# Will this change to a Trainium2 kernel pass its check?

The kernel runs 3 model parts in a row (f5, fnetb, gmlpl) on the 8 cores of one Trainium2 chip. It is written with Tile and Bass and kept as a source tree under src/, which a build step joins into one file. The check builds it, runs it in the instruction-level simulator with the race detector on, and compares the outputs with a reference. The source before the change passes.

## The change

~~~diff
--- a/src/common/consts.py
+++ b/src/common/consts.py
@@ -6,7 +6,7 @@
     Slot("c.zero", (128, 512), BF16, "start", "end"),
     Slot("c.turn", (128, 128), BF16, "start", "f5.qkv"),
     Slot("c.eps", (128, 2), F32, "start", "end"),
-    Slot("c.half", (2, 128), BF16, "start", "fb.down0"),
+    Slot("c.half", (2, 128), BF16, "start", "fb.mix1"),
     Slot("c.avg", (128, 128), F32, "start", "end"),
     Slot("c.dif", (128, 128), F32, "start", "end"),
 ]
--- a/src/common/pe.py
+++ b/src/common/pe.py
@@ -4,6 +4,9 @@
     for i, (lhs, rhs) in enumerate(pairs):
         done = k.nc.tensor.matmul(out, lhsT=lhs, rhs=rhs, start=start and i == 0, stop=stop and i == last)
     return done
+def seed(k, out, rows):
+    for i, x in enumerate(rows):
+        k.nc.tensor.matmul(out, lhsT=k["c.idb"][:], rhs=x, start=i == 0, stop=False)
 def transpose(k, out, in_):
     n = in_.shape[0]
     return k.nc.tensor.transpose(out, in_, k["c.idb"][:n, :n])
--- a/src/f5/hand.py
+++ b/src/f5/hand.py
@@ -1,10 +1,11 @@
 def store_next(k):
     k.exchange.store([(k.outs[0].rearrange("(j p) c -> p j c", p=128)[:, 2:6, 0:768], k["fb.x0"][:])])
-def send(k):
-    y, side, low = k["f5.y"], k["f5.side"], k["f5.low"]
-    parts = [(lambda r, j=j: side[16 * r : 16 * r + 16, j, :], y[16 * j : 16 * j + 16, 768:1024]) for j in range(4)]
-    parts += [(lambda r, j=j: low[16 * r : 16 * r + 16, j, :], y[64 + 16 * j : 80 + 16 * j, :]) for j in range(2)]
-    k.exchange.to_root([side[:], low[:]], parts)
+def send_side(k):
+    y, side = k["f5.y"], k["f5.side"]
+    k.exchange.to_root([side[:]], [(lambda r, j=j: side[16 * r : 16 * r + 16, j, :], y[16 * j : 16 * j + 16, 768:1024]) for j in range(4)])
+def send_low(k):
+    y, low = k["f5.y"], k["f5.low"]
+    k.exchange.to_root([low[:]], [(lambda r, j=j: low[16 * r : 16 * r + 16, j, :], y[64 + 16 * j : 80 + 16 * j, :]) for j in range(2)])
 def store(k):
     out = k.outs[0].rearrange("(j p) c -> p j c", p=128)
     k.exchange.store([(out[:, 2:6, 768:1024], k["f5.side"][:]), (out[:, 0:2, :], k["f5.low"][:])])
--- a/src/fnetb/ffn.py
+++ b/src/fnetb/ffn.py
@@ -1,6 +1,6 @@
 from src.common import bias
-from src.common.ctx import ACT, ALU
-from src.common.pe import accumulate, transpose
+from src.common.ctx import ACT
+from src.common.pe import accumulate, seed, transpose
 from src.fnetb.config import HALF, KD, KH, OWN, W_DOWN, W_UP
 CUTS = ((0, 8), (8, KH))
 def enter(k):
@@ -19,11 +19,11 @@
 def bend(k, hid, bank, cut):
     src = bank[:, 0, : OWN * (cut[1] - cut[0])].rearrange("p (m t) -> p m t", t=OWN)
     return k.tables.activate(hid[:, slice(*cut), :], src, ACT.Gelu_apprx_tanh)
-def down(k, n, hid, bank, tiles, last=KH - 1):
+def down(k, n, hid, bank, tiles, ours=False):
     for t in tiles:
         for h in range(2):
             done = k.nc.tensor.matmul(
-                bank[64 * h : 64 * h + 64, 0, :HALF], lhsT=hid[:, t, :], rhs=W_DOWN[n].view(k, t, HALF * h, HALF), start=t == 0, stop=t == last
+                bank[64 * h : 64 * h + 64, 0, :HALF], lhsT=hid[:, t, :], rhs=W_DOWN[n].view(k, t, HALF * h, HALF), start=t == 0 and not ours, stop=t == KH - 1 and not ours
             )
     return done
 def theirs(k, n):
@@ -40,7 +40,7 @@
             last = down(k, n, k["fb.hidU"], total, range(*cut))
         pipe.mark("pe", last)
     return total
-def run(k, n):
+def run(k, n, residual):
     for i, cut in enumerate(CUTS):
         bank = k.arena.bank("fb.hid", i)
         up(k, n, k["fb.x1T"], bank, cut)
@@ -50,7 +50,8 @@
         copy(out=give[:, cut], in_=total[:, 0, cut])
     k.exchange.to_partner([(k["fb.take"][:], give[:])])
     ours = k.arena.bank("fb.ours")
-    down(k, n, k["fb.hidT"], ours, range(KH), last=None)
+    seed(k, ours[:, 0, :HALF], [x[:] for x in residual])
+    down(k, n, k["fb.hidT"], ours, range(KH), ours=True)
     nc.tensor.matmul(ours[:, 0, :HALF], lhsT=k["c.idb"][:], rhs=k["fb.take"][:], start=False, stop=True)
-    nc.vector.tensor_tensor(out=k["fb.z"][:], in0=ours[:, 0, :HALF], in1=k["fb.res"][:], op=ALU.add)
+    return ours[:, 0, :HALF]
 
--- a/src/fnetb/hand.py
+++ b/src/fnetb/hand.py
@@ -5,7 +5,7 @@
         cut = slice(384 * h, 384 * h + 384)
         k.exchange.gather([(k["fb.x0"][:, :, cut], y[0:64, cut], BY_TOKEN)], i=16)
     for h in range(2):
-        k.nc.vector.tensor_copy(out=k["fb.own"][64 * h : 64 * h + 64, :], in_=y[0:64, 384 * h : 384 * h + 384])
+        k.nc.vector.tensor_copy(out=k["fb.first"][64 * h : 64 * h + 64, :], in_=y[0:64, 384 * h : 384 * h + 384])
 def again(k):
     for h in range(2):
         out = k["fb.x1"][:, :, 384 * h : 384 * h + 384]
--- a/src/fnetb/mix.py
+++ b/src/fnetb/mix.py
@@ -1,5 +1,4 @@
-from src.common.ctx import ALU
-from src.common.pe import accumulate, transpose
+from src.common.pe import accumulate, seed, transpose
 from src.fnetb.config import HALF, KD, W_COS, W_SIN
 def prepare(k):
     ps = k.arena.bank("fb.cst")[:, 0, :].rearrange("p (j c) -> p j c", c=128)
@@ -19,13 +18,15 @@
         for h in range(2):
             k.nc.tensor.matmul(
                 ps[64 * h : 64 * h + 64, :], lhsT=k["fb.ab"][:, c, 64 * s : 64 * s + 64], rhs=w.view(k, c, HALF * h, HALF),
-                start=c + s == 0, stop=c == KD - 1 and s == 1,
+                start=False, stop=c == KD - 1 and s == 1,
             )
-def run(k, n):
+def begin(k, own):
+    ps = k.arena.bank("fb.channels")[:, 0, :HALF]
+    seed(k, ps, [x[:] for x in own])
+    return ps
+def run(k, n, ps):
     for c in range(KD):
         tokens(k, n, c)
-    ps = k.arena.bank("fb.channels")[:, 0, :HALF]
     for c in range(KD):
         channels(k, ps, c)
-    return k.nc.vector.tensor_tensor(out=k["fb.z"][:], in0=ps, in1=k["fb.own"][:], op=ALU.add)
 
--- a/src/fnetb/norm.py
+++ b/src/fnetb/norm.py
@@ -1,26 +1,28 @@
 from src.common.ctx import ACT, ALU
 from src.common.norm import moments
 from src.common.pe import warm
-def run(k, name, out16, out32=None, shift=None):
-    nc, z, st = k.nc, k["fb.z"], k["fb.stat"]
-    moments(k, st[:, 6:8], st[:, 0:6].unsqueeze(1), [z[:]])
+def run(k, name, z, out16, out32=None, shift=None):
+    nc, st = k.nc, k["fb.stat"]
+    moments(k, st[:, 6:8], st[:, 0:6].unsqueeze(1), [z])
     ps = k.arena.bank("fb.moments")[:, 0, :]
     nc.tensor.matmul(ps[:, 0:2], lhsT=k["c.avg"][:], rhs=st[:, 6:8], start=True, stop=True)
     nc.tensor.matmul(ps[:, 2:3], lhsT=k["c.dif"][:], rhs=st[:, 6:7], start=True, stop=True)
     warm(k, 1.1, "fb.warm2")
-    nc.vector.tensor_copy(out=st[:, 9:11], in_=ps[:, 1:3])
-    nc.vector.scalar_tensor_tensor(
-        out=st[:, 11:12], in0=st[:, 10:11], scalar=st[:, 10:11], in1=st[:, 9:10], op0=ALU.mult, op1=ALU.add
-    )
-    k.tables.activate(st[:, 12:13], st[:, 11:12], ACT.Sqrt, bias=k["c.eps"][:, 0:1])
+    nc.scalar.activation(out=st[:, 11:12], in_=ps[:, 2:3], func=ACT.Square)
+    nc.vector.tensor_scalar(out=st[:, 10:11], in0=ps[:, 1:2], scalar1=k["c.eps"][:, 0:1], scalar2=None, op0=ALU.add)
+    k.tables.activate(st[:, 12:13], st[:, 11:12], ACT.Sqrt, bias=st[:, 10:11])
     if name[0] == "a":
         k.tables.swap(ACT.Gelu_apprx_tanh)
     xg = k["fb.xg"]
-    nc.vector.scalar_tensor_tensor(
-        out=xg[:], in0=z[:], scalar=ps[:, 0:1], in1=k[f"fb.g_{name}"][:], op0=ALU.subtract, op1=ALU.mult
-    )
+    nc.vector.scalar_tensor_tensor(out=xg[:], in0=z, scalar=ps[:, 0:1], in1=k[f"fb.g_{name}"][:], op0=ALU.subtract, op1=ALU.mult)
     nc.vector.reciprocal(out=st[:, 12:13], in_=st[:, 12:13])
     for out, add in ((out16, k[f"fb.b_{name}"][:]), (out32, shift)):
         if out is not None:
             nc.vector.scalar_tensor_tensor(out=out, in0=xg[:], scalar=st[:, 12:13], in1=add, op0=ALU.mult, op1=ALU.add)
+def split(k, name, x, high=None):
+    if high is None:
+        high = k[f"{name}h"]
+        k.nc.scalar.copy(out=high[:], in_=x[:])
+    k.nc.vector.tensor_tensor(out=k[f"{name}l"][:], in0=x[:], in1=high[:], op=ALU.subtract)
+    return high, k[f"{name}l"]
 
--- a/src/fnetb/plan.py
+++ b/src/fnetb/plan.py
@@ -5,16 +5,19 @@
     *W_SIN.slots("f5.attend", "fb.mix1"),
     Slot("fb.ct", (128, 512), BF16, "f5.attend", "f5.hand"),
     Slot("fb.cst", (128, 4, 128), BF16, "f5.down", "fb.mix1"),
-    Slot("fb.vec", (2, 10, HALF), BF16, "f5.attend", "fb.down0"),
+    Slot("fb.vec", (2, 10, HALF), BF16, "f5.attend", "fb.mix1"),
     *[Slot(f"fb.{v}_{n}", (128, HALF), BF16, "f5.proj", "fb.down1") for v in "gb" for n in NORMS],
     *W_UP[0].slots("f5.attend", "fb.up0"),
-    *W_DOWN[0].slots("f5.attend", "fb.down0", "f5.proj", (2, 3, 4, 5)),
-    *W_UP[1].slots("f5.proj", "fb.up1", "f5.up", (2,)),
+    *W_DOWN[0].slots("f5.proj", "fb.down0"),
+    *W_UP[1].slots("f5.proj", "fb.up1", "fb.mix0", (2,)),
     *W_DOWN[1].slots("fb.mix0", "fb.down1", "fb.mix1", (4, 5)),
     *[Slot(f"fb.x{n}", (128, 4, 768), BF16, first, last) for n, first, last in ((0, "f5.attend", "g.out"), (1, "f5.hand", "fb.mix1"))],
-    Slot("fb.own", (128, HALF), F32, "f5.hand", "fb.mix1"),
+    Slot("fb.first", (128, HALF), BF16, "f5.hand", "fb.mix0"),
+    Slot("fb.own", (128, HALF), F32, "fb.down0", "fb.mix1"),
+    Slot("fb.ownl", (128, HALF), BF16, "fb.down0", "fb.mix1"),
+    Slot("fb.resh", (128, HALF), BF16, "fb.mix0", "fb.down1"),
+    Slot("fb.resl", (128, HALF), BF16, "fb.mix0", "fb.down1"),
     Slot("fb.ab", (128, KD, 128), BF16, "fb.mix0", "fb.mix1"),
-    Slot("fb.z", (128, HALF), F32, "fb.mix0", "fb.down1"),
     Slot("fb.stat", (128, 16), F32, "fb.mix0", "fb.down1"),
     Slot("fb.xg", (128, HALF), F32, "fb.mix0", "fb.down1"),
     Slot("fb.xa", (128, HALF), BF16, "fb.mix0", "fb.down1"),
--- a/src/gmlpl/inner.py
+++ b/src/gmlpl/inner.py
@@ -57,17 +57,18 @@
         nc.vector.scalar_tensor_tensor(out=at, in0=k["g.total"][:], scalar=st[:, j, MEAN : MEAN + 1], in1=ps, op0=ALU.mult, op1=ALU.subtract)
         nc.vector.scalar_tensor_tensor(out=at, in0=at, scalar=st[:, j, NEG : NEG + 1], in1=k["g.rest"][:], op0=ALU.mult, op1=ALU.add)
         k.tables.activate(at, at, ACT.Gelu_apprx_tanh)
+    k.tables.swap(ACT.Sqrt)
     for j in range(2):
         nc.vector.bn_stats(out=k["g.bn"][:, j, :], in_=v[:, j, :])
     k.exchange.gather([(k["g.bns"][:], k["g.bn"][:], "R p j s -> S p j R s")])
-def other_half(k):
+def other_norm(k):
     nc, st = k.nc, k["g.stat"]
     for j in range(2):
         center(k, k["g.xn"][:, j, :], k["g.x"][:, j, :], st[:, j, MEAN : MEAN + 1], st[:, j, RS : RS + 1])
     flip(k, k["g.xn"], k["g.hT"], [nc.scalar.copy, nc.vector.tensor_copy, nc.scalar.copy])
+def other_half(k):
     for m in range(KC):
         ps = k.arena.bank("g.u", m)[:, 0, :256]
         accumulate(k, ps, [(k["g.wuf"][:, t, 128 * m : 128 * m + 128], k["g.hT"][:, t, :]) for t in range(KX)])
         k.tables.activate(k["g.uT"][:, m, :], ps, ACT.Gelu_apprx_tanh, bias=k["g.bu"][:, m : m + 1])
-    k.tables.swap(ACT.Sqrt)
 
--- a/src/gmlpl/outer.py
+++ b/src/gmlpl/outer.py
@@ -1,17 +1,18 @@
 import concourse.bass as bass
 from src.common import bias
-from src.common.ctx import ALU
+from src.common.ctx import ACT, ALU
 from src.common.norm import center, rstd
-from src.common.pe import accumulate, warm
+from src.common.pe import accumulate
 from src.gmlpl.config import KC, W_OUT, column
-def gate(k):
+def stats(k):
     nc, st = k.nc, k["g.stat"]
     for j in range(2):
         nc.vector.bn_aggr(out=st[:, j, 0:2], in_=k["g.bns"][:, j, :, :])
-    rstd(k, st[:, :, 2:3], st[:, :, 1:2], k["c.eps"][:, 1:2])
+    rstd(k, st[:, :, 2:3], st[:, :, 1:2], k["c.eps"][:, 1:2], ACT.Gelu_apprx_tanh)
     for j in range(2):
         center(k, k["g.vn"][:, j, :], k["g.v"][:, j, :], st[:, j, 0:1], st[:, j, 2:3])
-    warm(k, 1.2, "g.warm3")
+def gate(k):
+    nc = k.nc
     for m in range(KC):
         ps = k.arena.bank("g.side", m)[:, 0, :256]
         accumulate(k, ps, [(k["g.vn"][:, j, 128 * m : 128 * m + 128], k["g.wpT"][:, j, :]) for j in range(2)])
--- a/src/gmlpl/plan.py
+++ b/src/gmlpl/plan.py
@@ -1,16 +1,16 @@
 from src.common.arena import BF16, F32, Banks, Slot
 from src.gmlpl.config import CH, KC, KD, KX, N_ROWS, W_OUT, W_U, W_V
 SLOTS = [
-    *W_U.slots("fb.mix1", "fb.down1"),
-    *W_V.slots("fb.down0", "fb.mix1"),
+    *W_U.slots("fb.up1", "fb.down1"),
+    *W_V.slots("fb.mix0", "fb.mix1"),
     *W_OUT.slots("fb.down1", "g.out"),
-    Slot("g.rows", (32, 128), BF16, "f5.attend", "f5.hand"),
-    Slot("g.cols", (128, N_ROWS), F32, "f5.hand", "g.out"),
-    Slot("g.wp", (128, 2, 256), BF16, "f5.attend", "f5.hand"),
-    Slot("g.wpT", (128, 2, 256), BF16, "f5.hand", "g.out"),
-    Slot("g.ones", (128, 128), BF16, "f5.hand", "fb.mix1"),
-    Slot("g.pos", (128, 256), F32, "f5.hand", "f5.hand"),
-    Slot("g.add", (128, KC, 256), F32, "f5.hand", "g.out"),
+    Slot("g.rows", (32, 128), BF16, "f5.attend", "fb.mix1"),
+    Slot("g.cols", (128, N_ROWS), F32, "fb.mix1", "g.out"),
+    Slot("g.wp", (128, 2, 256), BF16, "f5.attend", "fb.mix1"),
+    Slot("g.wpT", (128, 2, 256), BF16, "fb.mix1", "g.out"),
+    Slot("g.ones", (128, 128), BF16, "fb.mix1", "fb.mix1"),
+    Slot("g.pos", (128, 256), F32, "fb.mix1", "fb.mix1"),
+    Slot("g.add", (128, KC, 256), F32, "fb.mix1", "g.out"),
     Slot("g.x", (128, 2, 768), BF16, "fb.down0", "g.out"),
     Slot("g.x8", (128, 2, 1024), BF16, "g.in", "g.out"),
     Slot("g.stat", (128, 2, 32), F32, "g.in", "g.out"),
@@ -39,14 +39,12 @@
 BANKS = {
     "g.wpT": Banks((6,), 1, BF16),
     "g.cols": Banks((7,)),
-    "g.add": Banks((0, 6)),
+    "g.add": Banks((0, 7)),
     "g.xT": Banks((0, 1, 2), 1, BF16),
     "g.warm": Banks((5,)),
     "g.rows": Banks((5, 6)),
     "g.v": Banks((3, 4)),
     "g.u": Banks((5, 6, 7)),
-    "g.warm2": Banks((4,)),
-    "g.warm3": Banks((7,)),
     "g.side": Banks((0, 1, 2)),
     "g.part": Banks((3, 4, 5, 6)),
     "g.sum": Banks((7,)),
--- a/src/gmlpl/position.py
+++ b/src/gmlpl/position.py
@@ -10,6 +10,7 @@
     )
 def prepare(k):
     nc, wp, wpT = k.nc, k["g.wp"], k["g.wpT"]
+    nc.vector.memset(k["g.ones"][:], 1.0)
     columns(k, k["g.cols"], k["g.rows"], N_ROWS, "g.cols")
     ps = k.arena.bank("g.wpT")[:, 0, :512].rearrange("p (s t) -> p s t", s=2)
     for t in range(2):
@@ -18,7 +19,6 @@
     nc.vector.tensor_copy(out=wpT[:], in_=ps)
 def added(k):
     nc, rows, pos = k.nc, k.arena.bank("g.add", 0)[:, 0, :256], k.arena.bank("g.add", 1)[:, 0, :256]
-    nc.vector.memset(k["g.ones"][:], 1.0)
     accumulate(k, rows, [(k["g.ones"][:], k["g.wpT"][:, s, :]) for s in range(2)])
     accumulate(k, pos, [bias.pair(k, "g.pos", 128, 0, 256)])
     nc.scalar.copy(out=k["g.pos"][:], in_=pos)
--- a/src/schedule.py
+++ b/src/schedule.py
@@ -18,7 +18,7 @@
 ORDER += [f"fb.{stage}{n}" for n in range(2) for stage in ("mix", "up", "down")] + ["g.in", "g.out", "end"]
 SLOTS = consts.SLOTS + bias.SLOTS + stream.SLOTS + plan.SLOTS + fb_plan.SLOTS + g_plan.SLOTS
 BANKS = plan.BANKS | fb_plan.BANKS | g_plan.BANKS
-TAIL = ("fb.y1T", "fb.take", "g.x", "g.bns", "fb.out", "g.parts", "g.out")
+TAIL = ("fb.y1T", "f5.low", "fb.take", "g.x", "g.bns", "fb.out", "g.parts", "g.out")
 ENGINES = {getattr(mybir.EngineType, name) for name in ("PE", "Activation", "DVE", "Pool", "SP")}
 def run(k):
     with k.tc.sbuf_pool(name="arena", bufs=1) as sbuf, k.tc.psum_pool(name="banks", bufs=1) as psum:
@@ -45,11 +45,10 @@
     g_load.small(k)
     fb_load.fourier(k)
     fb_load.up(k, 0)
-    fb_load.down(k, 0, (0, 1))
     attend.run(k)
     k.stream.pause(k.exchange.last)
-    fb_load.down(k, 0, (2, 3, 4, 5))
-    fb_load.up(k, 1, (0, 1))
+    fb_load.down(k, 0)
+    fb_load.up(k, 1, (0,))
     k.exchange.ready(*(k[name][:] for name in ("f5.g2T", "f5.take", "fb.x0")), sends=5)
     position.mask(k)
     proj.gate(k, 0)
@@ -57,51 +56,58 @@
     proj.run(k)
     ffn.run(k)
     k.stream.pause(arrived=k["f5.g2T"][0:1, 0, 0:1])
-    fb_load.up(k, 1, (2,))
+    fb_load.up(k, 1, (1,))
     fb_hand.enter(k)
     k.stream.pause(arrived=k["fb.x0"][0:1, 0, 0:1])
-    k.exchange.ready(*(k[name][:] for name in ("fb.y1T", "fb.take", "f5.side", "f5.low", "fb.x1")), sends=5)
+    k.exchange.ready(*(k[name][:] for name in ("fb.y1T", "f5.side", "fb.take", "fb.x1")), sends=5)
     fb_mix.prepare(k)
-    fb_load.spread(k, 1)
-    position.prepare(k)
-    position.added(k)
+    warm(k, 3.2, "fb.warm")
 def fnetb(k):
+    own = [k["fb.first"]]
     for n in range(2):
-        fb_mix.run(k, n)
+        z = fb_mix.begin(k, own)
+        fb_mix.run(k, n, z)
         if n == 0:
-            fb_load.down(k, 1, (0, 1, 2, 3))
-            hand.store_next(k)
+            fb_load.up(k, 1, (2,))
+            fb_load.down(k, 1, (0, 1))
+            g_load.half(k, "v")
         else:
             fb_load.down(k, 1, (4, 5))
-            g_load.half(k, "u")
-        fb_norm.run(k, f"a{n}", k["fb.xa"][:], k["fb.res"][:], k["fb.bb"][:, n, :])
+            hand.store_next(k)
+        fb_norm.run(k, f"a{n}", z, k["fb.xa"][:], k["fb.res"][:], k["fb.bb"][:, n, :])
         fb_ffn.enter(k)
-        fb_ffn.run(k, n)
-        k.stream.pause(arrived=k["fb.take"][0:1, 0:1])
+        residual = fb_norm.split(k, "fb.res", k["fb.res"])
+        hand.send_low(k) if n else hand.send_side(k)
+        k.stream.pause(arrived=k["fb.y1T"][0:1, 0, 0:1])
+        g_load.half(k, "u") if n else fb_load.down(k, 1, (2, 3))
+        z = fb_ffn.run(k, n, residual)
         if n == 0:
-            g_load.half(k, "v")
-            hand.send(k)
-            fb_norm.run(k, "b0", k["fb.x2"][:], k["fb.own"][:], k["fb.b_b0"][:])
+            fb_norm.run(k, "b0", z, k["fb.x2"][:], k["fb.own"][:], k["fb.b_b0"][:])
             fb_hand.again(k)
+            own = fb_norm.split(k, "fb.own", k["fb.own"], k["fb.x2"])
             k.stream.pause(arrived=k["fb.x1"][0:1, 0, 0:1])
-            k.exchange.ready(*(k[name][:] for name in TAIL), sends=8)
+            k.exchange.ready(*(k[name][:] for name in TAIL), sends=9)
+            position.prepare(k)
+            fb_load.spread(k, 1)
             inner.prepare_v(k)
-            warm(k, 1.5, "fb.warm")
+            position.added(k)
         else:
-            hand.store(k)
-            fb_norm.run(k, "b1", k["fb.x2"][:])
+            fb_norm.run(k, "b1", z, k["fb.x2"][:])
             fb_hand.leave(k)
             k.stream.pause(arrived=k["g.x"][0:1, 0, 0:1])
             g_load.out(k)
             inner.prepare_u(k)
-            warm(k, 1.5, "g.warm")
+            warm(k, 2.0, "g.warm")
 def gmlpl(k):
     inner.gate_half(k)
     fb_hand.send(k)
     k.stream.pause(arrived=k["g.bns"][0:1, 0, 0, 0:1].bitcast(BF16))
     fb_hand.store(k)
+    hand.store(k)
+    inner.other_norm(k)
+    outer.residual(k)
+    outer.stats(k)
     inner.other_half(k)
-    outer.residual(k)
     outer.gate(k)
     outer.project(k)
     outer.finish(k)
~~~

## Review

Nothing has been read yet. The change moves slots, splits one send to the root into two, and folds residual additions into matmul banks. First question: in what order does src/schedule.py run the stages, and how does it build TAIL and the ready sends?

~~~text
$ cat -n src/schedule.py | sed -n '1,80p'
1	from concourse import mybir
2	from src.common import bias, consts, pipeline, stream
3	from src.common.arena import BF16, Arena, BankRing
4	from src.common.exchange import Exchange
5	from src.common.pe import warm
6	from src.common.tables import Tables
7	from src.f5 import attend, ffn, front, hand, load, plan, proj, qkv
8	from src.fnetb import ffn as fb_ffn
9	from src.fnetb import hand as fb_hand
10	from src.fnetb import load as fb_load
11	from src.fnetb import mix as fb_mix
12	from src.fnetb import norm as fb_norm
13	from src.fnetb import plan as fb_plan
14	from src.gmlpl import inner, outer, position
15	from src.gmlpl import load as g_load
16	from src.gmlpl import plan as g_plan
17	ORDER = ["start", "f5.front", "f5.qkv", "f5.attend", "f5.proj", "f5.up", "f5.down", "f5.hand"]
18	ORDER += [f"fb.{stage}{n}" for n in range(2) for stage in ("mix", "up", "down")] + ["g.in", "g.out", "end"]
19	SLOTS = consts.SLOTS + bias.SLOTS + stream.SLOTS + plan.SLOTS + fb_plan.SLOTS + g_plan.SLOTS
20	BANKS = plan.BANKS | fb_plan.BANKS | g_plan.BANKS
21	TAIL = ("fb.y1T", "fb.take", "g.x", "g.bns", "fb.out", "g.parts", "g.out")
22	ENGINES = {getattr(mybir.EngineType, name) for name in ("PE", "Activation", "DVE", "Pool", "SP")}
23	def run(k):
24	    with k.tc.sbuf_pool(name="arena", bufs=1) as sbuf, k.tc.psum_pool(name="banks", bufs=1) as psum:
25	        k.arena = Arena(sbuf, psum, SLOTS, BANKS, ORDER)
26	        k.exchange, k.stream, k.tables, k.pipe = Exchange(k.tc), stream.Stream(k), Tables(k), pipeline.Pipeline(k)
27	        with k.tc.manual_schedule(engines=ENGINES):
28	            f5(k)
29	            fnetb(k)
30	            gmlpl(k)
31	def f5(k):
32	    consts.identity(k)
33	    load.first(k)
34	    k.exchange.ready(k["f5.modrows"][:])
35	    bias.clear(k)
36	    front.run(k)
37	    load.second(k)
38	    qkv.run(k, BankRing(k.arena, "f5.ring"))
39	    load.biases(k)
40	    load.small(k)
41	    fb_load.biases(k)
42	    g_load.biases(k)
43	    fb_load.rows(k)
44	    fb_load.vectors(k)
45	    g_load.small(k)
46	    fb_load.fourier(k)
47	    fb_load.up(k, 0)
48	    fb_load.down(k, 0, (0, 1))
49	    attend.run(k)
50	    k.stream.pause(k.exchange.last)
51	    fb_load.down(k, 0, (2, 3, 4, 5))
52	    fb_load.up(k, 1, (0, 1))
53	    k.exchange.ready(*(k[name][:] for name in ("f5.g2T", "f5.take", "fb.x0")), sends=5)
54	    position.mask(k)
55	    proj.gate(k, 0)
56	    fb_load.spread(k, 0)
57	    proj.run(k)
58	    ffn.run(k)
59	    k.stream.pause(arrived=k["f5.g2T"][0:1, 0, 0:1])
60	    fb_load.up(k, 1, (2,))
61	    fb_hand.enter(k)
62	    k.stream.pause(arrived=k["fb.x0"][0:1, 0, 0:1])
63	    k.exchange.ready(*(k[name][:] for name in ("fb.y1T", "fb.take", "f5.side", "f5.low", "fb.x1")), sends=5)
64	    fb_mix.prepare(k)
65	    fb_load.spread(k, 1)
66	    position.prepare(k)
67	    position.added(k)
68	def fnetb(k):
69	    for n in range(2):
70	        fb_mix.run(k, n)
71	        if n == 0:
72	            fb_load.down(k, 1, (0, 1, 2, 3))
73	            hand.store_next(k)
74	        else:
75	            fb_load.down(k, 1, (4, 5))
76	            g_load.half(k, "u")
77	        fb_norm.run(k, f"a{n}", k["fb.xa"][:], k["fb.res"][:], k["fb.bb"][:, n, :])
78	        fb_ffn.enter(k)
79	        fb_ffn.run(k, n)
80	        k.stream.pause(arrived=k["fb.take"][0:1, 0:1])
~~~

Lines 17 to 80 of src/schedule.py show the stage list, TAIL as a tuple of seven names and ready with sends of 5 at lines 53 and 63. Next question: how does Exchange count ready, sends and arrivals, and which engines does it use?

~~~text
$ cat -n src/common/exchange.py | sed -n '1,80p'
1	import concourse.bass as bass
2	from concourse import mybir
3	from concourse.replica_groups import CoreAddress, get_dma_mask_from_physical, logical_to_physical_core_id
4	from src.common.ctx import CORES
5	from src.common.order import until
6	ALL = [list(range(CORES))]
7	ROOT = 0
8	def rank_of(arm):
9	    return arm.logical % CORES
10	def route(arm, rank):
11	    target = logical_to_physical_core_id(arm.logical - rank_of(arm) + rank, arm.node_id_4)
12	    at = CoreAddress.from_physical(target)
13	    return dict(pid=at.pnc, routing_id=at.rid, dma_engine_mask=get_dma_mask_from_physical(arm.pa.phys, target))
14	class Exchange:
15	    def __init__(self, tc):
16	        self.tc, self.block, self.cc, self.sent, self.last = tc, None, None, 0, None
17	    def ready(self, *outs, sends=1):
18	        self.block = self.tc.collective(replica_groups=ALL, shared_outs=list(outs), sems=sends)
19	        self.cc, self.sent = self.block.__enter__(), 0
20	    def _send(self, parts, how, sizes, behind=None):
21	        got, inc = self.cc.sems[self.sent], 0
22	        for out, mine, pattern in parts:
23	            inc += self.cc.remote_dma_broadcast_einops(out, mine, remote_sem=got, sizes=sizes, **{how: pattern})
24	            if behind is not None:
25	                until(self, self.cc.last_trigger.ins, behind)
26	        self.last = self.cc.last_trigger
27	        self.cc.wait_inc(got, inc, acquire=[out for out, _, _ in parts])
28	        self._next()
29	    def _next(self):
30	        self.sent += 1
31	        if self.sent == len(self.cc.sems):
32	            self.block.__exit__(None, None, None)
33	    def gather(self, parts, behind=None, **sizes):
34	        self._send(parts, "repeat", sizes, behind)
35	    def arms(self, *engines):
36	        for arm in self.tc.SwitchCoreId([getattr(mybir.EngineType, e) for e in engines], n=128):
37	            yield arm, rank_of(arm)
38	    def to_partner(self, parts):
39	        got = self.cc.sems[self.sent]
40	        for arm, rank in self.arms("Pool"):
41	            how = route(arm, rank ^ 1)
42	            assert how["dma_engine_mask"] == 0xFFFF
43	            to = dict(rid=how["routing_id"], pnc=how["pid"], write_sem=got.sem)
44	            pieces = [([bass.Src(mine)], [bass.Dst(out, **to)]) for out, mine in parts]
45	            self.cc.remote_dma_fused([bass.RemoteDMATransfer(dma_engine_mask=0xFFFF, pieces=pieces)])
46	        self.cc.wait_inc(got, 16, acquire=[out for out, _ in parts])
47	        self._next()
48	    def to_root(self, outs, parts, own=True):
49	        got = self.cc.sems[self.sent]
50	        for arm, rank in self.arms("Pool"):
51	            how = route(arm, ROOT)
52	            if own or rank != ROOT:
53	                to = dict(rid=how["routing_id"], pnc=how["pid"], write_sem=got.sem)
54	                pieces = [([bass.Src(mine)], [bass.Dst(view(rank), **to)]) for view, mine in parts]
55	                self.cc.remote_dma_fused([bass.RemoteDMATransfer(dma_engine_mask=how["dma_engine_mask"], pieces=pieces)])
56	            if rank == ROOT:
57	                base, node = arm.logical - rank, arm.node_id_4
58	                cores = [logical_to_physical_core_id(base + r, node) for r in range(CORES) if own or r != ROOT]
59	                self.cc.wait_inc(got, sum(get_dma_mask_from_physical(c, arm.pa.phys).bit_count() for c in cores), acquire=list(outs))
60	        self._next()
61	    def store(self, parts):
62	        for _, rank in self.arms("SP"):
63	            for out, in_ in parts if rank == ROOT else ():
64	                self.tc.nc.sync.dma_start(out=out, in_=in_)
65	    def scatter(self, parts, **sizes):
66	        self._send(parts, "rearrange", sizes)
~~~

Exchange takes one semaphore per send and closes the block after the last. Lines 17 to 80 of src/schedule.py also show that Arena is built from SLOTS, BANKS and ORDER. Next question: how does src/common/arena.py place slots, and does it check stage lifetimes against actual use?

~~~text
$ cat -n src/common/arena.py | sed -n '1,80p'
1	import random
2	from dataclasses import dataclass
3	from concourse import mybir
4	F32, BF16 = mybir.dt.float32, mybir.dt.bfloat16
5	SBUF_BYTES = 206 * 1024
6	BANK_BYTES = 2048
7	WIDTH = {F32: 4, BF16: 2}
8	@dataclass(frozen=True)
9	class Slot:
10	    name: str
11	    shape: tuple
12	    dtype: object
13	    first: str
14	    last: str
15	    @property
16	    def nbytes(self):
17	        size = WIDTH[self.dtype]
18	        for n in self.shape[1:]:
19	            size *= n
20	        return -(-size // 32) * 32
21	def pack(slots, index):
22	    at, done = {}, []
23	    for s in slots:
24	        lo, hi = index[s.first], index[s.last]
25	        spot = 0
26	        for a, b in sorted((a, b) for a, b, i, j in done if i <= hi and lo <= j):
27	            if spot + s.nbytes <= a:
28	                break
29	            spot = max(spot, b)
30	        if spot + s.nbytes > SBUF_BYTES:
31	            return None
32	        at[s.name] = spot
33	        done.append((spot, spot + s.nbytes, lo, hi))
34	    return at
35	def place(slots, order):
36	    index = {stage: i for i, stage in enumerate(order)}
37	    for i, stage in enumerate(order):
38	        live = sum(s.nbytes for s in slots if index[s.first] <= i <= index[s.last])
39	        assert live <= SBUF_BYTES, f"{stage} needs {live} bytes of {SBUF_BYTES}"
40	    for seed in range(400):
41	        noise = random.Random(seed)
42	        span = {s.name: (index[s.last] - index[s.first] + 1) * (1 + (noise.random() if seed else 0)) for s in slots}
43	        at = pack(sorted(slots, key=lambda s: (-span[s.name], -s.nbytes)), index)
44	        if at:
45	            return at
46	    raise AssertionError("no packing found: shorten the life of some slots")
47	@dataclass(frozen=True)
48	class Banks:
49	    firsts: tuple
50	    count: int = 1
51	    dtype: object = F32
52	class Arena:
53	    def __init__(self, sbuf, psum, slots, banks, order):
54	        self.sbuf, self.psum, self.banks = sbuf, psum, banks
55	        self.slots = {s.name: s for s in slots}
56	        assert len(self.slots) == len(slots), "two slots have the same name"
57	        self.at = place(slots, order)
58	        self.live = {}
59	    def __getitem__(self, name):
60	        if name not in self.live:
61	            s, flat = self.slots[name], name.replace(".", "_")
62	            self.live[name] = self.sbuf.tile(list(s.shape), s.dtype, name=flat, tag=flat, offset=self.at[name])
63	        return self.live[name]
64	    def bank(self, use, i=0):
65	        b = self.banks[use]
66	        first = b.firsts[i % len(b.firsts)]
67	        name = f"bank{first}_{b.count}_{'f' if b.dtype == F32 else 'h'}"
68	        shape = [128, b.count, BANK_BYTES // WIDTH[b.dtype]]
69	        return self.psum.tile(shape, b.dtype, name=name, tag=name, offset=first * BANK_BYTES)
70	class BankRing:
71	    def __init__(self, arena, use):
72	        self.arena, self.use, self.turn = arena, use, 0
73	    def next(self):
74	        self.turn += 1
75	        return self.arena.bank(self.use, self.turn - 1)
~~~

The function pack at lines 21 to 34 of src/common/arena.py places slots by their sizes and declared stages, not by their actual use. Arena.__getitem__ at lines 59 to 63 creates a tile at first use at a fixed offset. Next question: which SBUF stages and banks does src/fnetb/plan.py declare, in particular fb.channels, fb.ours, fb.moments, fb.warm and fb.warm2?

~~~text
$ cat -n src/fnetb/plan.py | sed -n '1,70p'
1	from src.common.arena import BF16, F32, Banks, Slot
2	from src.fnetb.config import HALF, KD, KH, NORMS, OWN, W_COS, W_DOWN, W_SIN, W_UP
3	SLOTS = [
4	    *W_COS.slots("f5.attend", "fb.mix1"),
5	    *W_SIN.slots("f5.attend", "fb.mix1"),
6	    Slot("fb.ct", (128, 512), BF16, "f5.attend", "f5.hand"),
7	    Slot("fb.cst", (128, 4, 128), BF16, "f5.down", "fb.mix1"),
8	    Slot("fb.vec", (2, 10, HALF), BF16, "f5.attend", "fb.down0"),
9	    *[Slot(f"fb.{v}_{n}", (128, HALF), BF16, "f5.proj", "fb.down1") for v in "gb" for n in NORMS],
10	    *W_UP[0].slots("f5.attend", "fb.up0"),
11	    *W_DOWN[0].slots("f5.attend", "fb.down0", "f5.proj", (2, 3, 4, 5)),
12	    *W_UP[1].slots("f5.proj", "fb.up1", "f5.up", (2,)),
13	    *W_DOWN[1].slots("fb.mix0", "fb.down1", "fb.mix1", (4, 5)),
14	    *[Slot(f"fb.x{n}", (128, 4, 768), BF16, first, last) for n, first, last in ((0, "f5.attend", "g.out"), (1, "f5.hand", "fb.mix1"))],
15	    Slot("fb.own", (128, HALF), F32, "f5.hand", "fb.mix1"),
16	    Slot("fb.ab", (128, KD, 128), BF16, "fb.mix0", "fb.mix1"),
17	    Slot("fb.z", (128, HALF), F32, "fb.mix0", "fb.down1"),
18	    Slot("fb.stat", (128, 16), F32, "fb.mix0", "fb.down1"),
19	    Slot("fb.xg", (128, HALF), F32, "fb.mix0", "fb.down1"),
20	    Slot("fb.xa", (128, HALF), BF16, "fb.mix0", "fb.down1"),
21	    Slot("fb.res", (128, HALF), F32, "fb.mix0", "fb.down1"),
22	    Slot("fb.bb", (128, 2, HALF), F32, "f5.proj", "fb.down1"),
23	    Slot("fb.x1T", (128, KD, OWN), BF16, "fb.mix0", "fb.up1"),
24	    Slot("fb.y1T", (128, KD, OWN), BF16, "f5.hand", "fb.up1"),
25	    Slot("fb.hidT", (128, KH, OWN), BF16, "fb.up0", "fb.down1"),
26	    Slot("fb.hidU", (128, KH, OWN), BF16, "fb.up0", "fb.down1"),
27	    Slot("fb.give", (128, HALF), BF16, "fb.down0", "fb.down1"),
28	    Slot("fb.take", (128, HALF), BF16, "f5.hand", "fb.down1"),
29	    Slot("fb.x2", (128, HALF), BF16, "fb.down0", "g.in"),
30	    Slot("fb.out", (128, 2, 768), BF16, "fb.mix1", "g.out"),
31	]
32	BANKS = {
33	    "fb.cst": Banks((4,), 1, BF16),
34	    "fb.spread": Banks((2, 3, 7)),
35	    "fb.warm": Banks((1,)),
36	    "fb.tokens": Banks((0, 1, 2, 3)),
37	    "fb.channels": Banks((4,)),
38	    "fb.moments": Banks((5,)),
39	    "fb.warm2": Banks((7,)),
40	    "fb.x1T": Banks((6,), 1, BF16),
41	    "fb.hid": Banks((0, 1, 2, 7)),
42	    "fb.ours": Banks((3,)),
43	    "fb.theirs": Banks((4,)),
44	}
~~~

Lines 50 to 69 of src/common/arena.py show a bank as a fresh PSUM tile per request at a fixed offset. Next question: which other stages and banks does src/gmlpl/plan.py declare?

~~~text
$ cat -n src/gmlpl/plan.py | sed -n '1,60p'
1	from src.common.arena import BF16, F32, Banks, Slot
2	from src.gmlpl.config import CH, KC, KD, KX, N_ROWS, W_OUT, W_U, W_V
3	SLOTS = [
4	    *W_U.slots("fb.mix1", "fb.down1"),
5	    *W_V.slots("fb.down0", "fb.mix1"),
6	    *W_OUT.slots("fb.down1", "g.out"),
7	    Slot("g.rows", (32, 128), BF16, "f5.attend", "f5.hand"),
8	    Slot("g.cols", (128, N_ROWS), F32, "f5.hand", "g.out"),
9	    Slot("g.wp", (128, 2, 256), BF16, "f5.attend", "f5.hand"),
10	    Slot("g.wpT", (128, 2, 256), BF16, "f5.hand", "g.out"),
11	    Slot("g.ones", (128, 128), BF16, "f5.hand", "fb.mix1"),
12	    Slot("g.pos", (128, 256), F32, "f5.hand", "f5.hand"),
13	    Slot("g.add", (128, KC, 256), F32, "f5.hand", "g.out"),
14	    Slot("g.x", (128, 2, 768), BF16, "fb.down0", "g.out"),
15	    Slot("g.x8", (128, 2, 1024), BF16, "g.in", "g.out"),
16	    Slot("g.stat", (128, 2, 32), F32, "g.in", "g.out"),
17	    Slot("g.xn", (128, 2, 768), BF16, "g.in", "g.in"),
18	    Slot("g.xT", (128, KX, 256), BF16, "g.in", "g.in"),
19	    Slot("g.hT", (128, KX, 256), BF16, "g.in", "g.in"),
20	    Slot("g.wvf", (128, KX, CH), BF16, "fb.mix1", "g.in"),
21	    Slot("g.wuf", (128, KX, CH), BF16, "fb.down1", "g.in"),
22	    Slot("g.extra", (128, CH), F32, "fb.mix1", "fb.down1"),
23	    Slot("g.shift", (128, KD), BF16, "fb.mix1", "fb.down1"),
24	    Slot("g.total", (128, CH), F32, "fb.mix1", "g.in"),
25	    Slot("g.rest", (128, CH), F32, "fb.mix1", "g.in"),
26	    Slot("g.bu", (128, KC), F32, "fb.down1", "g.in"),
27	    Slot("g.v", (128, 2, CH), F32, "g.in", "g.out"),
28	    Slot("g.uT", (128, KC, 256), BF16, "g.in", "g.out"),
29	    Slot("g.bn", (128, 2, 6), F32, "g.in", "g.in"),
30	    Slot("g.bns", (128, 2, 8, 6), F32, "fb.mix1", "g.out"),
31	    Slot("g.vn", (128, 2, CH), BF16, "g.out", "g.out"),
32	    Slot("g.side", (128, KC, 256), BF16, "g.out", "g.out"),
33	    Slot("g.gated", (128, KC, 256), BF16, "g.out", "g.out"),
34	    Slot("g.part", (128, 2, 1024), BF16, "g.out", "g.out"),
35	    Slot("g.parts", (128, 8, 2, 128), BF16, "fb.mix1", "g.out"),
36	    Slot("g.res", (128, 2, 128), BF16, "g.out", "g.out"),
37	    Slot("g.out", (128, 2, 1024), BF16, "fb.mix1", "end"),
38	]
39	BANKS = {
40	    "g.wpT": Banks((6,), 1, BF16),
41	    "g.cols": Banks((7,)),
42	    "g.add": Banks((0, 6)),
43	    "g.xT": Banks((0, 1, 2), 1, BF16),
44	    "g.warm": Banks((5,)),
45	    "g.rows": Banks((5, 6)),
46	    "g.v": Banks((3, 4)),
47	    "g.u": Banks((5, 6, 7)),
48	    "g.warm2": Banks((4,)),
49	    "g.warm3": Banks((7,)),
50	    "g.side": Banks((0, 1, 2)),
51	    "g.part": Banks((3, 4, 5, 6)),
52	    "g.sum": Banks((7,)),
53	}
~~~

The first 80 lines of src/schedule.py stop inside fnetb. Next question: what is the order of sends, pauses, loads and ready in the remainder of fnetb and in gmlpl?

~~~text
$ cat -n src/schedule.py | sed -n '80,115p'
80	        k.stream.pause(arrived=k["fb.take"][0:1, 0:1])
81	        if n == 0:
82	            g_load.half(k, "v")
83	            hand.send(k)
84	            fb_norm.run(k, "b0", k["fb.x2"][:], k["fb.own"][:], k["fb.b_b0"][:])
85	            fb_hand.again(k)
86	            k.stream.pause(arrived=k["fb.x1"][0:1, 0, 0:1])
87	            k.exchange.ready(*(k[name][:] for name in TAIL), sends=8)
88	            inner.prepare_v(k)
89	            warm(k, 1.5, "fb.warm")
90	        else:
91	            hand.store(k)
92	            fb_norm.run(k, "b1", k["fb.x2"][:])
93	            fb_hand.leave(k)
94	            k.stream.pause(arrived=k["g.x"][0:1, 0, 0:1])
95	            g_load.out(k)
96	            inner.prepare_u(k)
97	            warm(k, 1.5, "g.warm")
98	def gmlpl(k):
99	    inner.gate_half(k)
100	    fb_hand.send(k)
101	    k.stream.pause(arrived=k["g.bns"][0:1, 0, 0, 0:1].bitcast(BF16))
102	    fb_hand.store(k)
103	    inner.other_half(k)
104	    outer.residual(k)
105	    outer.gate(k)
106	    outer.project(k)
107	    outer.finish(k)
~~~

fb_norm.run in the change takes z as a PSUM view and uses k.tables. Next question: what does src/fnetb/ffn.py do in full, including the partner send, the banks and the reads of fb.x1T?

~~~text
$ cat -n src/fnetb/ffn.py | sed -n '1,60p'
1	from src.common import bias
2	from src.common.ctx import ACT, ALU
3	from src.common.pe import accumulate, transpose
4	from src.fnetb.config import HALF, KD, KH, OWN, W_DOWN, W_UP
5	CUTS = ((0, 8), (8, KH))
6	def enter(k):
7	    tr = k.arena.bank("fb.x1T")[:, 0, :].rearrange("p (k t) -> p k t", t=128)
8	    for c in range(3):
9	        transpose(k, tr[:, c, :], k["fb.xa"][:, 128 * c : 128 * c + 128])
10	    out = k["fb.x1T"][:].rearrange("p (h c) t -> p h c t", h=2)
11	    k.nc.vector.tensor_copy(out=out, in_=tr[:, :3, :].rearrange("p c (h t) -> p h c t", h=2))
12	    k.exchange.to_partner([(k["fb.y1T"][:], k["fb.x1T"][:])])
13	def up(k, n, x, bank, cut):
14	    for m in range(*cut):
15	        out = bank[:, 0, OWN * (m - cut[0]) : OWN * (m - cut[0]) + OWN]
16	        pairs = [(W_UP[n].view(k, t, 128 * m, 128), x[:, t, :]) for t in range(KD)]
17	        last = accumulate(k, out, [bias.column(k, f"fb.up{n}", OWN, 128 * m)] + pairs)
18	    return last
19	def bend(k, hid, bank, cut):
20	    src = bank[:, 0, : OWN * (cut[1] - cut[0])].rearrange("p (m t) -> p m t", t=OWN)
21	    return k.tables.activate(hid[:, slice(*cut), :], src, ACT.Gelu_apprx_tanh)
22	def down(k, n, hid, bank, tiles, last=KH - 1):
23	    for t in tiles:
24	        for h in range(2):
25	            done = k.nc.tensor.matmul(
26	                bank[64 * h : 64 * h + 64, 0, :HALF], lhsT=hid[:, t, :], rhs=W_DOWN[n].view(k, t, HALF * h, HALF), start=t == 0, stop=t == last
27	            )
28	    return done
29	def theirs(k, n):
30	    pipe, banks, total = k.pipe, [k.arena.bank("fb.hid", 2 + i) for i in range(2)], k.arena.bank("fb.theirs")
31	    tiles = [k["fb.y1T"], k["fb.hidU"], k["c.idb"], k["c.bias"], *W_UP[n].tiles_of(k), *W_DOWN[n].tiles_of(k), *banks, total]
32	    with pipe.section(tiles):
33	        ready = []
34	        for bank, cut in zip(banks, CUTS):
35	            pipe.wait("act", pipe.mark("pe", up(k, n, k["fb.y1T"], bank, cut)))
36	            ready.append(pipe.mark("act", bend(k, k["fb.hidU"], bank, cut)))
37	        k.tables.swap(ACT.Sqrt)
38	        for mark, cut in zip(ready, CUTS):
39	            pipe.wait("pe", mark)
40	            last = down(k, n, k["fb.hidU"], total, range(*cut))
41	        pipe.mark("pe", last)
42	    return total
43	def run(k, n):
44	    for i, cut in enumerate(CUTS):
45	        bank = k.arena.bank("fb.hid", i)
46	        up(k, n, k["fb.x1T"], bank, cut)
47	        bend(k, k["fb.hidT"], bank, cut)
48	    total, give, nc = theirs(k, n), k["fb.give"], k.nc
49	    for copy, cut in ((nc.scalar.copy, slice(0, 160)), (nc.vector.tensor_copy, slice(160, HALF))):
50	        copy(out=give[:, cut], in_=total[:, 0, cut])
51	    k.exchange.to_partner([(k["fb.take"][:], give[:])])
52	    ours = k.arena.bank("fb.ours")
53	    down(k, n, k["fb.hidT"], ours, range(KH), last=None)
54	    nc.tensor.matmul(ours[:, 0, :HALF], lhsT=k["c.idb"][:], rhs=k["fb.take"][:], start=False, stop=True)
55	    nc.vector.tensor_tensor(out=k["fb.z"][:], in0=ours[:, 0, :HALF], in1=k["fb.res"][:], op=ALU.add)
~~~

Next question: which gathers, sends and stores does src/fnetb/hand.py make, on which tiles?

~~~text
$ cat -n src/fnetb/hand.py | sed -n '1,45p'
1	BY_TOKEN = "R (j i) c -> S (R i) j c"
2	def enter(k):
3	    y = k["f5.y"]
4	    for h in range(2):
5	        cut = slice(384 * h, 384 * h + 384)
6	        k.exchange.gather([(k["fb.x0"][:, :, cut], y[0:64, cut], BY_TOKEN)], i=16)
7	    for h in range(2):
8	        k.nc.vector.tensor_copy(out=k["fb.own"][64 * h : 64 * h + 64, :], in_=y[0:64, 384 * h : 384 * h + 384])
9	def again(k):
10	    for h in range(2):
11	        out = k["fb.x1"][:, :, 384 * h : 384 * h + 384]
12	        k.exchange.gather([(out, k["fb.x2"][64 * h : 64 * h + 64, :], BY_TOKEN)], i=16)
13	def leave(k):
14	    x2 = k["fb.x2"]
15	    k.exchange.gather([(k["g.x"][:, :, 384 * h : 384 * h + 384], x2[64 * h + 32 : 64 * h + 64, :], BY_TOKEN) for h in range(2)], i=16)
16	def send(k):
17	    out, x2 = k["fb.out"], k["fb.x2"]
18	    parts = [
19	        (lambda r, j=j, h=h: out[16 * r : 16 * r + 16, j, 384 * h : 384 * h + 384], x2[64 * h + 16 * j : 64 * h + 16 * j + 16, :])
20	        for h in range(2) for j in range(2)
21	    ]
22	    k.exchange.to_root([out[:]], parts)
23	def store(k):
24	    out = k.outs[1].rearrange("(j p) c -> p j c", p=128)
25	    k.exchange.store([(out[:, 2:4, :], k["g.x"][:]), (out[:, 0:2, :], k["fb.out"][:])])
~~~

Hazards opened: packing of SBUF, f5.low moved to the later ready block, Square outside the table bookkeeping, bank 4 seeded before tokens, and side sent and its arrivals announced before take. The diff moves the Sqrt swap inside src/gmlpl/inner.py. Question: which tiles and banks do prepare_v, prepare_u and gate_half use there, and in which order?

~~~text
$ cat -n src/gmlpl/inner.py | sed -n '1,75p'
1	from src.common import bias
2	from src.common.ctx import ACT, ALU
3	from src.common.norm import center, moments
4	from src.common.pe import accumulate, transpose
5	from src.gmlpl.config import CH, KC, KD, KX, W_U, W_V, column
6	MEAN, VAR, RS, NEG = 24, 25, 26, 27
7	def fold(k, w, out):
8	    vector, extra = k.nc.vector, k["g.extra"]
9	    for t in range(KX):
10	        if t + KX < KD:
11	            vector.tensor_scalar_mul(extra[:], w.view(k, t + KX, 0, CH), column(k, "g_a0", t + KX))
12	            vector.scalar_tensor_tensor(
13	                out=out[:, t, :], in0=w.view(k, t, 0, CH), scalar=column(k, "g_a0", t), in1=extra[:], op0=ALU.mult, op1=ALU.add
14	            )
15	        else:
16	            vector.tensor_scalar_mul(out[:, t, :], w.view(k, t, 0, CH), column(k, "g_a0", t))
17	def prepare_v(k):
18	    nc, shift = k.nc, k["g.shift"]
19	    fold(k, W_V, k["g.wvf"])
20	    nc.vector.tensor_copy(out=shift[:], in_=k["g.cols"][:, 8:16])
21	    total, rest = (k.arena.bank("g.rows", i)[:, 0, :CH] for i in range(2))
22	    accumulate(k, rest, [(shift[:, t : t + 1].broadcast_to([128, 128]), W_V.view(k, t, 0, CH)) for t in range(KD)] + [bias.pair(k, "g.v", 128, 0, CH)])
23	    nc.scalar.copy(out=k["g.rest"][:], in_=rest)
24	    accumulate(k, total, [(k["g.ones"][:], k["g.wvf"][:, t, :]) for t in range(KX)])
25	    nc.scalar.copy(out=k["g.total"][:], in_=total)
26	def prepare_u(k):
27	    fold(k, W_U, k["g.wuf"])
28	    ps = k.arena.bank("g.cols")[:, 0, :KC]
29	    for m in range(KC):
30	        accumulate(k, ps[:, m : m + 1], [(W_U.view(k, t, 128 * m, 128), k["g.shift"][:, t : t + 1]) for t in range(KD)])
31	    k.nc.vector.tensor_tensor(out=k["g.bu"][:], in0=ps, in1=k["g.cols"][:, 22 : 22 + KC], op=ALU.add)
32	def flip(k, x, out, evacuate):
33	    for b in range(KX // 2):
34	        ps = k.arena.bank("g.xT", b)[:, 0, :].rearrange("p (c t) -> p c t", t=256)
35	        for c in range(2):
36	            for j in range(2):
37	                transpose(k, ps[:, c, 128 * j : 128 * j + 128], x[:, j, 256 * b + 128 * c : 256 * b + 128 * c + 128])
38	        evacuate[b](out=out[:, 2 * b : 2 * b + 2, :], in_=ps[:, :2, :])
39	def stats(k):
40	    st, x = k["g.stat"], k["g.x"]
41	    for j in range(2):
42	        raw = st[:, j, 0:18].rearrange("p (c s) -> p c s", s=6)
43	        moments(k, st[:, j, MEAN : VAR + 1], raw, [x[:, j, 0:512], x[:, j, 512:768], x[:, j, 0:256]])
44	    k.tables.activate(st[:, :, RS : RS + 1], st[:, :, VAR : VAR + 1], ACT.Sqrt, bias=k["c.eps"][:, 1:2])
45	    k.tables.swap(ACT.Gelu_apprx_tanh)
46	    k.nc.vector.reciprocal(out=st[:, :, RS : RS + 1], in_=st[:, :, RS : RS + 1])
47	    k.nc.vector.tensor_scalar_mul(st[:, :, NEG : NEG + 1], st[:, :, RS : RS + 1], -1.0)
48	def gate_half(k):
49	    nc, v, st = k.nc, k["g.v"], k["g.stat"]
50	    flip(k, k["g.x"], k["g.xT"], [nc.scalar.copy] * 3)
51	    sums = [k.arena.bank("g.v", j)[:, 0, :CH] for j in range(2)]
52	    for j, ps in enumerate(sums):
53	        accumulate(k, ps, [(k["g.xT"][:, t, 128 * j : 128 * j + 128], k["g.wvf"][:, t, :]) for t in range(KX)])
54	    stats(k)
55	    for j, ps in enumerate(sums):
56	        at = v[:, j, :]
57	        nc.vector.scalar_tensor_tensor(out=at, in0=k["g.total"][:], scalar=st[:, j, MEAN : MEAN + 1], in1=ps, op0=ALU.mult, op1=ALU.subtract)
58	        nc.vector.scalar_tensor_tensor(out=at, in0=at, scalar=st[:, j, NEG : NEG + 1], in1=k["g.rest"][:], op0=ALU.mult, op1=ALU.add)
59	        k.tables.activate(at, at, ACT.Gelu_apprx_tanh)
60	    for j in range(2):
61	        nc.vector.bn_stats(out=k["g.bn"][:, j, :], in_=v[:, j, :])
62	    k.exchange.gather([(k["g.bns"][:], k["g.bn"][:], "R p j s -> S p j R s")])
63	def other_half(k):
64	    nc, st = k.nc, k["g.stat"]
65	    for j in range(2):
66	        center(k, k["g.xn"][:, j, :], k["g.x"][:, j, :], st[:, j, MEAN : MEAN + 1], st[:, j, RS : RS + 1])
67	    flip(k, k["g.xn"], k["g.hT"], [nc.scalar.copy, nc.vector.tensor_copy, nc.scalar.copy])
68	    for m in range(KC):
69	        ps = k.arena.bank("g.u", m)[:, 0, :256]
70	        accumulate(k, ps, [(k["g.wuf"][:, t, 128 * m : 128 * m + 128], k["g.hT"][:, t, :]) for t in range(KX)])
71	        k.tables.activate(k["g.uT"][:, m, :], ps, ACT.Gelu_apprx_tanh, bias=k["g.bu"][:, m : m + 1])
72	    k.tables.swap(ACT.Sqrt)
~~~

The diff calls outer.residual and outer.stats before other_half. Question: which tiles, banks and sends does src/gmlpl/outer.py use, and how many semaphores do project and finish take?

~~~text
$ cat -n src/gmlpl/outer.py | sed -n '1,70p'
1	import concourse.bass as bass
2	from src.common import bias
3	from src.common.ctx import ALU
4	from src.common.norm import center, rstd
5	from src.common.pe import accumulate, warm
6	from src.gmlpl.config import KC, W_OUT, column
7	def gate(k):
8	    nc, st = k.nc, k["g.stat"]
9	    for j in range(2):
10	        nc.vector.bn_aggr(out=st[:, j, 0:2], in_=k["g.bns"][:, j, :, :])
11	    rstd(k, st[:, :, 2:3], st[:, :, 1:2], k["c.eps"][:, 1:2])
12	    for j in range(2):
13	        center(k, k["g.vn"][:, j, :], k["g.v"][:, j, :], st[:, j, 0:1], st[:, j, 2:3])
14	    warm(k, 1.2, "g.warm3")
15	    for m in range(KC):
16	        ps = k.arena.bank("g.side", m)[:, 0, :256]
17	        accumulate(k, ps, [(k["g.vn"][:, j, 128 * m : 128 * m + 128], k["g.wpT"][:, j, :]) for j in range(2)])
18	        nc.vector.scalar_tensor_tensor(
19	            out=k["g.side"][:, m, :], in0=ps, scalar=column(k, "g_s0", m), in1=k["g.add"][:, m, :], op0=ALU.mult, op1=ALU.add
20	        )
21	        nc.vector.tensor_tensor(out=k["g.gated"][:, m, :], in0=k["g.side"][:, m, :], in1=k["g.uT"][:, m, :], op=ALU.mult)
22	def project(k):
23	    nc, part, banks = k.nc, k["g.part"], [k.arena.bank("g.part", i)[:, 0, :] for i in range(4)]
24	    for m in range(KC):
25	        for i, ps in enumerate(banks):
26	            j, n = divmod(i, 2)
27	            lhs, rhs = k["g.gated"][:, m, 128 * j : 128 * j + 128], W_OUT.view(k, m, 512 * n, 512)
28	            nc.tensor.matmul(ps, lhsT=lhs, rhs=rhs, start=m == 0, stop=m == KC - 1)
29	    for i, ps in enumerate(banks):
30	        j, n = divmod(i, 2)
31	        copy = nc.vector.tensor_copy if n else nc.scalar.copy
32	        copy(out=part[:, j, 512 * n : 512 * n + 512], in_=ps)
33	        if n:
34	            k.exchange.scatter([(k["g.parts"][:, :, j, :], part[:, j, :], "R p (S c) -> S p R c")])
35	def residual(k):
36	    nc, x, x8 = k.nc, k["g.x"], k["g.x8"]
37	    nc.gpsimd.tensor_copy(out=x8[:, :, 0:768], in_=x[:])
38	    nc.gpsimd.tensor_copy(out=x8[:, :, 768:1024], in_=x[:, :, 0:256])
39	    nc.gpsimd.tensor_copy(out=k["g.res"][:], in_=x8[:, :, bass.ds(k.pid["pool"] * 128, 128)])
40	def finish(k):
41	    ps = k.arena.bank("g.sum")[:, 0, :256]
42	    accumulate(k, ps, [bias.pair(k, "g.out", 128, 0, 256)] + [(k["c.idb"][:], k["g.parts"][:, r, :, :]) for r in range(8)])
43	    out = k["g.out"]
44	    k.nc.vector.tensor_tensor(out=out[:, :, 0:128], in0=ps.rearrange("p (j c) -> p j c", j=2), in1=k["g.res"][:], op=ALU.add)
45	    parts = [(lambda rank, j=j: out[:, j, 128 * rank : 128 * rank + 128], out[:, j, 0:128]) for j in range(2)]
46	    k.exchange.to_root([out[:]], parts, own=False)
47	    k.exchange.store([(k.outs[2].rearrange("(j p) c -> p j c", p=128), out[:])])
~~~

Sends after TAIL count 1 each for y1T, low, take, g.x, g.bns, fb.out, two scatters and g.out, 9 in all. New hazard: g.vn and g.res start at g.out but are now written before other_half reads g.wuf, g.hT and g.bu. The arena lets tiles with disjoint declared stages share bytes, so real access order matters. Where does Tile handle tile release and overlap?

~~~text
$ grep -rnE 'overlap|def release|auto_release|released|offset=' docs
(library or docs, not printed)
~~~

The grep in docs pointed, among other places, to docs/trainium-docs/programming-models/02-tile.md, which has a section on tiles placed by offset. It has not yet shown what happens when an older tile is used after a newer one over its bytes was written. Question: what does that section say on such late use?

~~~text
$ cat -n docs/trainium-docs/programming-models/02-tile.md | sed -n '28,72p'
(library or docs, not printed)
~~~

Line 48 of 02-tile.md says, for tiles placed by offset, that the first write to a tile waits for the last use of those tiles that share its bytes and were written before it. A late use then likely costs a wait, and the danger weighed here is a cycle. What manual_schedule does with a wait on a later instruction stays unanswered; so do Square's table set, the effect of the changed PSUM group flags and the exact packing, none of which was worked out. They are weighed as open. What does the check on the changed kernel give?

## Verdict

1. The change seeds residuals into PSUM, splits the root send, and moves loads, position work and gmlpl statistics.
2. Semaphores: the block before mix keeps 5 sends (y1T, side, take, two x1). The block opened with TAIL sends y1T, low, take, g.x, g.bns, fb.out, two scatters, g.out: 9, as declared. In program order every core sends side after y1T and before take, so likely no cycle.
3. g.ones is set before prepare_v. Closed.
4. Banks: z lies in bank 4 or 3; moments use 5, warm2 7, x1T 6. Theirs takes bank 4 after norm a has read z. Closed.
5. Weighs most: g.vn and g.res start at g.out but are written before other_half reads g.wuf, g.hT, g.bu. Where they share bytes and the older tiles were written earlier, line 48 of 02-tile.md has the first write wait for their last use. other_half (inner.py lines 68 to 71) runs on PE and ACT and needs nothing from DVE or Pool after that write, so likely no cycle. Placement and manual order stay open.
6. Square's table, PSUM flags and packing stay open; each likely holds.

Forecast: passes.

## The check

~~~text
tile_stack_f5_fnetb_gmlpl.py: 40 modules, 1539 lines
Relative error of output 0 in the simulator: 2.510e-03
Relative error of output 1 in the simulator: 4.025e-03
Relative error of output 2 in the simulator: 5.648e-03
1 passed
~~~

## What the pass rests on

The check passed with errors of 2.510e-03, 4.025e-03 and 5.648e-03. The change puts inner.prepare_v between position.prepare and position.added, and moves the memset of g.ones into prepare. This call asks how the kernel fails when the memset returns to added, behind the matmul at inner.py line 24 that reads g.ones.

The order of the memset of g.ones guards the accumulate of g.total in inner.prepare_v, which uses g.ones as lhsT. In the changed schedule prepare_v runs after position.prepare and before position.added. With the memset back in added, the matmuls on PE read g.ones before any instruction has written it, so its bytes are unwritten or hold another slot's data from an earlier stage. The kernel should fail as a bad read in the simulator, unless Tile refuses a tile read before its first write.

~~~diff
--- a/src/gmlpl/position.py
+++ b/src/gmlpl/position.py
@@ -10,7 +10,6 @@
     )
 def prepare(k):
     nc, wp, wpT = k.nc, k["g.wp"], k["g.wpT"]
-    nc.vector.memset(k["g.ones"][:], 1.0)
     columns(k, k["g.cols"], k["g.rows"], N_ROWS, "g.cols")
     ps = k.arena.bank("g.wpT")[:, 0, :512].rearrange("p (s t) -> p s t", s=2)
     for t in range(2):
@@ -19,6 +18,7 @@
     nc.vector.tensor_copy(out=wpT[:], in_=ps)
 def added(k):
     nc, rows, pos = k.nc, k.arena.bank("g.add", 0)[:, 0, :256], k.arena.bank("g.add", 1)[:, 0, :256]
+    nc.vector.memset(k["g.ones"][:], 1.0)
     accumulate(k, rows, [(k["g.ones"][:], k["g.wpT"][:, s, :]) for s in range(2)])
     accumulate(k, pos, [bias.pair(k, "g.pos", 128, 0, 256)])
     nc.scalar.copy(out=k["g.pos"][:], in_=pos)
~~~

Bad read: the simulator likely reports that the matmul in inner.prepare_v reads g_ones bytes that are uninitialized or last written through another tensor. A refusal at the build is the less likely outcome.

~~~text
tile_stack_f5_fnetb_gmlpl.py: 40 modules, 1539 lines
E   concourse.bass_interp.WorkerFailure: Worker process crashed during simulation: 1 (exit code 1), 2 (exit code 1), 3 (exit code 1), 4 (exit code 1), 5 (exit code 1), 6 (exit code 1), 7 (exit code 1)
E   Worker 1 raised RuntimeError: Attempt to read data for sbuf tensor g_ones_2746 (id: 161) accessed memory that's potentially conflicting with
E     - fb_wdown0_5_1046 (debug: Some(OpDebugInfo(OpDebugInfoData { op_name: None, tensorizer_id: None, filename: Some("tile_stack_f5_fnetb_gmlpl.py"), lineno: Some(92), bass_funcname: Some("common_arena__Arena.__getitem__"), kernel_name: Some("test_tile_stack_f5_fnetb_gmlpl:timed_kernel"), 
E    [len(self.mem_ids) = 187]
E   caused by RuntimeError: in instruction I-5460: OpDebugInfo(OpDebugInfoData { op_name: None, tensorizer_id: None, filename: Some("tile_stack_f5_fnetb_gmlpl.py"), lineno: Some(183), bass_funcname: Some("common_pe__accumulate"), kernel_name: Some("test_tile_stack_f5_fnetb_gmlpl:timed_kernel"), 
E   (The other workers' errors are in this exception's `raised`, and on stderr.)
1 failed
~~~

## Why

The changed kernel passed. In src/schedule.py inner.prepare_v now stands after position.prepare and before position.added, and src/gmlpl/position.py sets g.ones in prepare, ahead of the matmuls in prepare_v that take it as lhsT. With only the memset moved back to added, nothing writes g.ones ahead of them, and worker 1 stopped in common_pe__accumulate: its read of g_ones met bytes potentially conflicting with fb_wdown0_5. The message does not name the caller; prepare_v is likely. The runs isolate that one order, and not the seeded PSUM banks, the split root send, the packing, or g.vn and g.res written before other_half. In these runs the kernel passed with the memset of g.ones before prepare_v in program order, as in the source before the change, and failed with it after.

Read before the verdict: src/schedule.py:1-80, src/common/exchange.py:1-80, src/common/arena.py:1-80, src/fnetb/plan.py:1-70, src/gmlpl/plan.py:1-60, src/schedule.py:80-115, src/fnetb/ffn.py:1-60, src/fnetb/hand.py:1-45, src/gmlpl/inner.py:1-75, src/gmlpl/outer.py:1-70, docs/trainium-docs/programming-models/02-tile.md:28-72.
